# Will this change to a Trainium2 kernel pass its check?

The kernel runs 3 model parts in a row (electra, cnx2, lstm) on the 8 cores of one Trainium2 chip. It is written with Tile and Bass and kept as a source tree under src/, which a build step joins into one file. The check builds it, runs it in the instruction-level simulator with the race detector on, and compares the outputs with a reference. The source before the change passes.

## The change

~~~diff
--- a/src/cnx2/conv.py
+++ b/src/cnx2/conv.py
@@ -4,14 +4,17 @@
 from src.cnx2 import plan
 from src.cnx2.config import D, EPS, KT, PAIR, SKIP, SOURCE, TAPS
 HALVES = 2
+STREAM_KB = (2400, 2400)
 def conv(env, b, w, win):
-    out = []
+    out, first = [], None
     for half in range(HALVES):
         u = env.bank(plan.CONV[half], [128, 384], F32, f"c{b}_u{half}")
         for i in range(3):
             k = 3 * half + i
-            chain(env.nc, u[0:PAIR, 128 * i:128 * i + 128], [(win[:, SOURCE[b][k], SKIP + j:SKIP + j + PAIR], w.diag[:, k, j, :]) for j in range(TAPS)])
+            one = chain(env.nc, u[0:PAIR, 128 * i:128 * i + 128], [(win[:, SOURCE[b][k], SKIP + j:SKIP + j + PAIR], w.diag[:, k, j, :]) for j in range(TAPS)])
+            first = first or one
         out.append(u[0:PAIR, :])
+    env.stream.go(STREAM_KB[b], after=first)
     return out
 def norm(env, b, w, u):
     nc = env.nc
--- a/src/cnx2/down.py
+++ b/src/cnx2/down.py
@@ -10,7 +10,7 @@
         y = env.bank(plan.DOWN[g], [128, 3, PAIR], F32, f"c{b}_y{g}")
         for i in range(3):
             m = 3 * g + i
-            chain(nc, y[:, i, :], [(w.down[:, k, 128 * m:128 * m + 128], hid[:, k, :]) for k in range(MT)])
+            chain(nc, y[:, i, :], [(w.down[k][:, 128 * m:128 * m + 128], hid[:, k, :]) for k in range(MT)])
         for i in range(3):
             m = 3 * g + i
             if g == 0:
--- a/src/cnx2/grn.py
+++ b/src/cnx2/grn.py
@@ -2,14 +2,16 @@
 from src.common.consts import ALU, F32, HALF0, HALF1
 from src.cnx2 import plan
 from src.cnx2.config import GRN_EPS, HID, MT
+STREAM_KB = 1200
 def share(env, ss, every):
     env.ex.gather([(every[:], ss[:], "R p m -> S p R m", {})], [every[:]])
 def factor(env, b, w, every):
     nc, c = env.nc, env.c
     g = env.tile(f"c_g{b}", [128, 96], F32)
     size, root, f, rsum, den = g[:, 0:24], g[:, 24:48], g[:, 48:60], g[:, 60:61], g[:, 61:62]
-    nc.vector.tensor_reduce(out=size.rearrange("p (h m) -> p h m", h=2), in_=every[:].rearrange("p (q h) m -> p h m q", h=2),
+    arrived = nc.vector.tensor_reduce(out=size.rearrange("p (h m) -> p h m", h=2), in_=every[:].rearrange("p (q h) m -> p h m q", h=2),
                             axis=mybir.AxisListType.X, op=ALU.add)
+    env.stream.go(STREAM_KB, after=arrived)
     nc.scalar.activation(out=root, in_=size, func=mybir.ActivationFunctionType.Sqrt, accum_out=rsum)
     tot = env.bank(plan.GRN, [128, 1], F32, f"c{b}_tot")
     nc.tensor.matmul(out=tot[:], lhsT=c.ones_f[:], rhs=rsum, start=True, stop=True)
--- a/src/cnx2/loads.py
+++ b/src/cnx2/loads.py
@@ -8,11 +8,17 @@
     w, I = Block(), lambda n: env.ins[f"cnx2_{n}{b}"]
     vectors = [("taps", I("taps").rearrange("j d -> (j d)"))] + [(n, I(n)) for n in ("grn", "g_a", "b_a", "b_down", "ls", "b_up")]
     w.rows = Rows(env, f"c_rows{b}", vectors)
-    env.stream.load(w.rows.loads())
-    w.up, w.down = env.tile(f"c_wup{b}", [128, KT, HALF], BF16), env.tile(f"c_wdn{b}", [128, MT, D], BF16)
-    up, down = I("w_up").rearrange("(k p) n -> p k n", p=128), I("w_down").rearrange("(k p) n -> p k n", p=128)
-    env.stream.load([(w.up, w.up[:, k, s], up[:, k, s]) for k in range(KT) for s in (slice(0, HALF // 2), slice(HALF // 2, HALF))])
-    env.stream.load([(w.down, w.down[:, k, :], down[:, k, :]) for k in range(MT)])
+    add = env.stream.add
+    add(w.rows.loads())
+    w.up, w.down = [], []
+    for k in range(0, KT, 2):
+        t = env.tile(f"c_wup{b}{k}", [128, 2, HALF], BF16)
+        w.up += [t[:, i, :] for i in range(2)]
+        add([(t, t[:, i, s], I("w_up")[128 * (k + i):128 * (k + i) + 128, s]) for i in range(2) for s in (slice(0, HALF // 2), slice(HALF // 2, HALF))])
+    for k in range(0, MT, 4):
+        t = env.tile(f"c_wdn{b}{k}", [128, 4, D], BF16)
+        w.down += [t[:, i, :] for i in range(4)]
+        add([(t, t[:, i, :], I("w_down")[128 * (k + i):128 * (k + i) + 128, :]) for i in range(4)])
     return w
 def columns(env, b, w):
     w.rows.columns(env.tile(f"c_cols{b}", [128, w.rows.n], F32), plan.VECS)
--- a/src/cnx2/plan.py
+++ b/src/cnx2/plan.py
@@ -4,7 +4,7 @@
     SLOTS += [
         Slot(f"c_ssall{_b}", 384, "load", f"down{_b}"),
         Slot(f"c_po{_b}", 1248, "load", f"down{_b}"), Slot(f"c_pr{_b}", 1248, "load", f"down{_b}"),
-        Slot(f"c_wup{_b}", 18432, "load", f"up{_b}"), Slot(f"c_wdn{_b}", 18432, "load", f"down{_b}"),
+        *(Slot(f"c_wup{_b}{k}", 6144, "load", f"up{_b}") for k in range(0, 6, 2)), *(Slot(f"c_wdn{_b}{k}", 6144, "load", f"down{_b}") for k in range(0, 12, 4)),
         Slot(f"c_rows{_b}", 256, "load", f"up{_b}"),
         Slot(f"c_cols{_b}", 384, "load", f"down{_b}"), Slot(f"c_bl{_b}", 32, "load", f"down{_b}"),
         Slot(f"c_diag{_b}", 10752, "load", f"conv{_b}"),
--- a/src/cnx2/up.py
+++ b/src/cnx2/up.py
@@ -14,7 +14,7 @@
         for i in range(GROUP):
             m = GROUP * g + i
             c = slice(128 * m, 128 * m + 128)
-            chain(nc, p[:, i, :], [w.rows.on_partitions("b_up", m, PAIR)] + [(w.up[:, k, c], h[:, k, :]) for k in range(KT)])
+            chain(nc, p[:, i, :], [w.rows.on_partitions("b_up", m, PAIR)] + [(w.up[k][:, c], h[:, k, :]) for k in range(KT)])
         nc.scalar.activation(out=hid[:, GROUP * g:GROUP * g + GROUP, :], in_=p[:], func=GELU)
         for m in range(GROUP * g, GROUP * g + GROUP):
             nc.vector.scalar_tensor_tensor(out=junk[:], in0=hid[:, m, :], scalar=1.0, in1=hid[:, m, :], op0=ALU.mult, op1=ALU.mult,
--- a/src/common/mm.py
+++ b/src/common/mm.py
@@ -1,5 +1,7 @@
 def chain(nc, out, pairs, start=True, stop=True):
-    n = len(pairs)
+    n, first = len(pairs), None
     for i, (lhsT, rhs) in enumerate(pairs):
-        nc.tensor.matmul(out=out, lhsT=lhsT, rhs=rhs, start=start and i == 0, stop=stop and i == n - 1, skip_group_check=not start)
+        one = nc.tensor.matmul(out=out, lhsT=lhsT, rhs=rhs, start=start and i == 0, stop=stop and i == n - 1, skip_group_check=not start)
+        first = first or one
+    return first
 
--- a/src/common/stream.py
+++ b/src/common/stream.py
@@ -1,17 +1,34 @@
+from collections import deque
+from math import prod
+from concourse import mybir
 RING = 16
+WAIT = mybir.DependencyInfo(mybir.DependencyClass.Sync, mybir.DependencyReason.DATA)
 class Stream:
     def __init__(self, tc):
         self.tc, self.n = tc, 0
         self.ring = [tc.alloc_semaphore(f"stream{i}") for i in range(RING)]
+        self.queue, self.after = deque(), None
     def load(self, loads, queue=None):
-        queue = queue or self.tc.nc.sync
-        if queue is self.tc.nc.gpsimd:
-            sem = self.tc.alloc_semaphore(f"stream_pool{self.n}")
+        tc = self.tc
+        queue = queue or tc.nc.sync
+        if queue is tc.nc.gpsimd:
+            sem = tc.alloc_semaphore(f"stream_pool{self.n}")
         else:
             sem = self.ring[self.n % RING]
         self.n += 1
         tiles = list({id(t): t for t, _, _ in loads}.values())
-        with self.tc.tile_critical(name=f"stream{self.n}", done={(sem, 16 * len(loads)): tiles}):
+        with tc.tile_critical(name=f"stream{self.n}", done={(sem, 16 * len(loads)): tiles}):
+            if self.after is not None and queue is tc.nc.sync:
+                tc.add_manual_dep(tc.active_crit_inst, self.after.ins.name, WAIT, reason="the stream stands still until here")
+                self.after = None
             for _, dst, src in loads:
                 queue.dma_start(out=dst, in_=src).then_inc(sem, 16)
+    def add(self, loads):
+        self.queue.append(loads)
+    def go(self, kb=1 << 20, after=None):
+        self.after = after
+        while self.queue and kb > 0:
+            group = self.queue.popleft()
+            kb -= sum(prod(dst.shape) for _, dst, _ in group) * 2 / 1024
+            self.load(group)
 
--- a/src/electra/ffn.py
+++ b/src/electra/ffn.py
@@ -11,7 +11,7 @@
         h = env.bank(plan.UP[g], [128, m1 - m0, OWN], F32, f"e_h{g}")
         for m in range(m0, m1):
             c = slice(128 * m, 128 * m + 128)
-            chain(nc, h[:, m - m0, :], [w.rows.on_partitions("b_up", m, OWN)] + [(w.wup[:, k, c], x1T[:, k, :]) for k in range(KT)])
+            chain(nc, h[:, m - m0, :], [w.rows.on_partitions("b_up", m, OWN)] + [(w.wup[k][:, c], x1T[:, k, :]) for k in range(KT)])
         nc.scalar.activation(out=hid[:, m0:m1, :], in_=h[:], func=GELU)
     env.preload(mybir.ActivationFunctionType.Sqrt)
     return hid
--- a/src/electra/loads.py
+++ b/src/electra/loads.py
@@ -23,18 +23,26 @@
     load([(w.first, w.first[0:1, 0:E], row("b_q")), (w.first, w.first[0:1, E:2 * E], row("b_k")), (w.first, w.first[1:2, 0:E], row("b_v"))], queue=nc.gpsimd)
     return w
 def second(env, w):
-    I = lambda n: env.ins["electra_" + n]
+    I, add, load = lambda n: env.ins["electra_" + n], env.stream.add, env.stream.load
+    wo = env.tile("e_wo", [128, KT, D], BF16)
+    w.wo = [wo[:, k, :] for k in range(KT)]
+    load([(wo, wo[16 * r:16 * r + 16, :, :], I("w_o")[64 * r:64 * r + 64, :].rearrange("(k p) n -> p k n", p=16)) for r in range(8)])
+    w.rows = Rows(env, "e_rows", [(n, I(n)) for n in (*NORMS, "b_o", "b_up", "b_down")])
+    load(w.rows.loads())
+    w.wup, w.wdn = [], []
+    for k in range(KT):
+        t = env.tile(f"e_wup{k}", [128, HID], BF16)
+        w.wup.append(t[:])
+        load([(t, t[:, s], I("w_up")[128 * k:128 * k + 128, s]) for s in (slice(0, HID // 2), slice(HID // 2, HID))])
+    pid = env.c.rank()
     w.xr = env.tile("e_xr", [OWN, D], BF16)
-    w.wo, w.wup, w.wdn = env.tile("e_wo", [128, KT, D], BF16), env.tile("e_wup", [128, KT, HID], BF16), env.tile("e_wdn", [128, HT, D], BF16)
-    w.rows = Rows(env, "e_rows", [(n, I(n)) for n in (*NORMS, "b_o", "b_up", "b_down")])
-    load, up, down = env.stream.load, I("w_up").rearrange("(k p) n -> p k n", p=128), I("w_down").rearrange("(k p) n -> p k n", p=128)
-    load([(w.wo, w.wo[16 * r:16 * r + 16, :, :], I("w_o")[64 * r:64 * r + 64, :].rearrange("(k p) n -> p k n", p=16)) for r in range(8)])
-    load(w.rows.loads())
-    load([(w.wup, w.wup[:, k, s], up[:, k, s]) for k in range(KT) for s in (slice(0, HID // 2), slice(HID // 2, HID))])
-    pid = env.c.rank()
     load([(w.xr, w.xr[0:LOW, :], I("x")[bass.ds(pid * LOW, LOW), :]), (w.xr, w.xr[LOW:OWN, :], I("x")[bass.ds(pid * HIGH + SPLIT, HIGH), :])])
     env.c.per_core(env.stream)
-    load([(w.wdn, w.wdn[:, k:k + 2, :], down[:, k:k + 2, :]) for k in range(0, HT, 2)])
+    down = I("w_down").rearrange("(k p) n -> p k n", p=128)
+    for k in range(0, HT, 4):
+        t = env.tile(f"e_wdn{k}", [128, 4, D], BF16)
+        w.wdn += [t[:, i, :] for i in range(4)]
+        add([(t, t[:, i:i + 2, :], down[:, k + i:k + i + 2, :]) for i in (0, 2)])
 def vectors(env, w):
     nc = env.nc
     w.rows.columns(env.tile("e_cols", [128, w.rows.n], F32), plan.VECS)
--- a/src/electra/plan.py
+++ b/src/electra/plan.py
@@ -8,7 +8,7 @@
     Slot("e_mixK", 640, "load", "proj"),
     Slot("e_y0lo", 2048, "load", "down0"), Slot("e_y0hi", 4096, "load", "down0"),
     Slot("e_xr", 1024, "load", "proj"), Slot("e_wo", 4096, "load", "proj"),
-    Slot("e_wup", 16384, "load", "ffn"), Slot("e_wdn", 16384, "load", "ffn"),
+    *(Slot(f"e_wup{k}", 4096, "load", "ffn") for k in range(4)), *(Slot(f"e_wdn{k}", 4096, "load", "ffn") for k in range(0, 16, 4)),
     *(Slot(f"e_s{n}", 1024, "load", "hand") for n in ("g_a", "b_a", "g_m", "b_m")),
     Slot("e_qT", 1280, "attend", "mix"), Slot("e_kT", 1280, "attend", "mix"), Slot("e_val", 640, "attend", "mix"),
     *(Slot(f"e_p{a}", 1280, "attend", "mix") for a in range(TT)),
--- a/src/electra/proj.py
+++ b/src/electra/proj.py
@@ -10,7 +10,7 @@
             lhsT, rhs = rows.on_columns(bias, k, OWN)
             env.nc.tensor.matmul(out=self.y[0:OWN, 128 * k:128 * k + 128], lhsT=lhsT, rhs=rhs, start=k == 0, stop=False, skip_group_check=True)
     def add(self, lhs, w, tiles):
-        chain(self.env.nc, self.y[0:OWN, :], [(lhs[:, k, :], w[:, k, :]) for k in tiles], start=False)
+        self.first = chain(self.env.nc, self.y[0:OWN, :], [(lhs[:, k, :], w[k]) for k in tiles], start=False)
         return self.y[0:OWN, :]
 def norm(env, n, y, residual, banks, gain, bias, turned):
     nc = env.nc
@@ -21,9 +21,12 @@
     rn.by_dve(z[:], v[:])
     turn_affine(env, banks, turned, z[:], OWN, KT, gain, bias, f"e_n{n}")
     return v, rn
+STREAM_KB = 4500
 def attention_output(env, w, mixK):
     pool = env.nc.gpsimd
-    y = Project(env, plan.PROJ, w.rows, "b_o", "e_y1").add(mixK, w.wo, range(KT))
+    p = Project(env, plan.PROJ, w.rows, "b_o", "e_y1")
+    y = p.add(mixK, w.wo, range(KT))
+    env.stream.go(STREAM_KB, after=p.first)
     x1T, x1 = env.tile("e_x1T", [128, KT, OWN], BF16), env.tile("e_x1", [OWN, D], F32)
     v, rn = norm(env, 1, y, w.xr[:], plan.NORM1, w.rows.col("g_a", KT), w.rows.col("b_a", KT), x1T)
     rn.by_dve(x1[:], v[:], pool)
--- a/src/lstm/gates.py
+++ b/src/lstm/gates.py
@@ -4,7 +4,7 @@
 SLOTS = ((0, 1), (2, 3, 4), (5,))
 BIAS = (4, 5, 0, 1, 2, 3)
 def stationary(w, small, slot, k):
-    return small[:, k, 128 * slot:128 * slot + 128] if slot < 2 else w[:, k, slot - 2, 0:A]
+    return small[:, k, 128 * slot:128 * slot + 128] if slot < 2 else w[k][:, slot - 2, 0:A]
 class Gates:
     def __init__(self, env, pair):
         self.env, self.pair = env, pair
--- a/src/lstm/loads.py
+++ b/src/lstm/loads.py
@@ -6,9 +6,8 @@
 class Weights:
     pass
 def gates(env):
-    w, pid, I, load = Weights(), env.c.pid, lambda n: env.ins["lstm_" + n], env.stream.load
+    w, pid, I, load = Weights(), env.c.pid, lambda n: env.ins["lstm_" + n], env.stream.add
     w.h0, w.c0 = env.tile("l_start", [SEQ, D], BF16), env.tile("l_c0", [SEQ, OWN], BF16)
-    w.wi, w.wb = env.tile("l_wi", [128, KT, GATES, OWN], BF16), env.tile("l_wb", [128, KT, GATES, OWN], BF16)
     w.rows = Rows(env, "l_rows", [("b_in", I("b_in")[0:6 * 128])] + [(n, I(n)) for n in ("b_o", "b_mup", "b_mdown", "g_m", "b_m")])
     env.nc.gpsimd.memset(w.rows.t[:, :], 0.0)
     rest = w.rows.loads(skip=("b_in",))
@@ -18,26 +17,41 @@
           (t, t[4:6, :].rearrange("q (h c) -> q h c", h=2), bias.rearrange("(q h) n -> q h n", h=2)[:, :, bass.ds(pid * OWN + A, B)]), *rest])
     cols = [bass.ds(pid * OWN + D * g, OWN) for g in range(GATES)]
     w_in = I("w_in").rearrange("(k p) n -> p k n", p=128)
-    half = KT // 2
-    load([(w.wi, w.wi[:, k:k + half, g, :], w_in[:, k:k + half, c]) for k in (0, half) for g, c in enumerate(cols)])
+    w.wi, w.wb = [], []
     back = I("w_back").rearrange("(r n) c -> r n c", r=8)
     head, tail = back[:, 0:A, :].rearrange("r p n -> p r n"), back[:, A:OWN, :].rearrange("r (k p) n -> k r p n", p=16)
-    load([(w.wb, w.wb[:, 0:KA, g, :], head[:, :, c]) for g, c in enumerate(cols)] +
-         [(w.wb, w.wb[:, KA + k, g, :], tail[k][:, :, c]) for k in range(KT - KA) for g, c in enumerate(cols)])
+    for n, out in (("i", w.wi), ("b", w.wb)):
+        for k in range(0, KT, 4):
+            t = env.tile(f"l_w{n}{k}", [128, 4, GATES, OWN], BF16)
+            out += [t[:, i, :, :] for i in range(4)]
+            if n == "i":
+                load([(t, t[:, :, g, :], w_in[:, k:k + 4, c]) for g, c in enumerate(cols)])
+            elif k < KA:
+                load([(t, t[:, :, g, :], head[:, k:k + 4, c]) for g, c in enumerate(cols)])
+            else:
+                load([(t, t[:, i, g, :], tail[i][:, :, c]) for i in range(4) for g, c in enumerate(cols)])
     return w
 def split(env, w):
     w.wiB, w.wbB = (env.tile(f"l_w{n}B", [128, KT, GATES * B], BF16) for n in "ib")
     for to, of in ((w.wiB, w.wi), (w.wbB, w.wb)):
-        env.nc.vector.tensor_copy(out=to[:].rearrange("p k (g n) -> p k g n", g=GATES), in_=of[:, :, :, A:OWN])
+        for k in range(KT):
+            env.nc.vector.tensor_copy(out=to[:, k, :].rearrange("p (g n) -> p g n", g=GATES), in_=of[k][:, :, A:OWN])
 def post(env, w):
-    I, load = lambda n: env.ins["lstm_" + n], env.stream.load
-    w.o, w.up, w.down = env.tile("l_wo", [128, KT, OWN], BF16), env.tile("l_wup", [128, KT, HOWN], BF16), env.tile("l_wdn", [128, HT, D], BF16)
+    I, load = lambda n: env.ins["lstm_" + n], env.stream.add
+    w.o = env.tile("l_wo", [128, KT, OWN], BF16)
     w_o = I("w_o").rearrange("(r n) c -> r n c", r=8)
     tail = w_o[:, A:OWN, :].rearrange("r (k p) c -> k r p c", p=16)
     load([(w.o, w.o[:, 0:KA, :], w_o[:, 0:A, :].rearrange("r p c -> p r c"))] + [(w.o, w.o[:, KA + k, :], tail[k]) for k in range(KT - KA)])
-    up, down = I("w_mup").rearrange("(k p) n -> p k n", p=128), I("w_mdown").rearrange("(k p) n -> p k n", p=128)
-    load([(w.up, w.up[:, k:k + 4, :], up[:, k:k + 4, :]) for k in range(0, KT, 4)])
-    load([(w.down, w.down[:, k, :], down[:, k, :]) for k in range(HT)])
+    w.up, w.down = [], []
+    up = I("w_mup").rearrange("(k p) n -> p k n", p=128)
+    for k in range(0, KT, 4):
+        t = env.tile(f"l_wup{k}", [128, 4, HOWN], BF16)
+        w.up += [t[:, i, :] for i in range(4)]
+        load([(t, t[:, i:i + 2, :], up[:, k + i:k + i + 2, :]) for i in (0, 2)])
+    for k in range(HT):
+        t = env.tile(f"l_wdn{k}", [128, D], BF16)
+        w.down.append(t[:])
+        load([(t, t[:, s], I("w_mdown")[128 * k:128 * k + 128, s]) for s in (slice(0, D // 2), slice(D // 2, D))])
 def selector(env, w):
     v, w.sel = env.tile("l_selv", [128, XT, OWN], F32), env.tile("l_sel", [128, XT, OWN], BF16)
     env.nc.gpsimd.iota(v[:], pattern=[[-128, XT], [1, OWN]], base=0, channel_multiplier=-1, allow_small_or_imprecise_dtypes=True)
@@ -51,8 +65,8 @@
     y = env.bank(plan.START, [128, HT], F32, "l_bgp")
     for m in range(HT):
         for k in range(KT):
-            nc.tensor.matmul(out=y[:, m:m + 1], lhsT=w.up[:, k, 128 * m:128 * m + 128], rhs=b[:, k:k + 1], start=k == 0, stop=k == KT - 1)
+            nc.tensor.matmul(out=y[:, m:m + 1], lhsT=w.up[k][:, 128 * m:128 * m + 128], rhs=b[:, k:k + 1], start=k == 0, stop=k == KT - 1)
     nc.vector.tensor_tensor(out=w.bg[:, 0:HT], in0=y[:], in1=w.rows.col("b_mup", HT), op=ALU.add)
     for k in range(KT):
-        nc.vector.tensor_scalar(out=w.wg[:, k, :], in0=w.up[:, k, :], scalar1=w.rows.col("g_m", i=k), scalar2=None, op0=ALU.mult)
+        nc.vector.tensor_scalar(out=w.wg[:, k, :], in0=w.up[k], scalar1=w.rows.col("g_m", i=k), scalar2=None, op0=ALU.mult)
 
--- a/src/lstm/mlp.py
+++ b/src/lstm/mlp.py
@@ -31,7 +31,7 @@
     for n in range(3):
         s = slice(512 * n, 512 * n + 512)
         y = env.bank(plan.POST[(n + 1) % 2], [128, 512], F32, f"l_yp{b}{n}")
-        chain(nc, y[:], [(hid[:, k, :], w.down[:, k, s]) for k in range(HT)])
+        chain(nc, y[:], [(hid[:, k, :], w.down[k][:, s]) for k in range(HT)])
         (nc.scalar.copy if n == 1 else nc.vector.tensor_copy)(out=part[:, s], in_=y[:])
     env.ex.scatter(dst[:], part[:], "R (S j) c -> S (R j) c", j=T // 8)
 
--- a/src/lstm/plan.py
+++ b/src/lstm/plan.py
@@ -1,11 +1,11 @@
 from src.common.arena import Slot
 from src.lstm.config import BATCHES
 SLOTS = [
-    Slot("l_wi", 18432, "conv0", "recur"), Slot("l_wb", 18432, "conv0", "recur"), Slot("l_wiB", 6144, "up1", "recur"), Slot("l_wbB", 6144, "up1", "recur"),
+    *(Slot(f"l_w{n}{k}", 6144, "conv0", "recur") for n in "ib" for k in (0, 4, 8)), Slot("l_wiB", 6144, "up1", "recur"), Slot("l_wbB", 6144, "up1", "recur"),
     Slot("l_rows", 256, "conv0", "tail"), Slot("l_cols", 192, "conv0", "tail"),
     Slot("l_start", 3072, "conv0", "pass"), Slot("l_startp", 3072, "conv0", "pass"), Slot("l_c0", 384, "conv0", "pass"),
     Slot("l_s0", 768, "conv0", "recur"), Slot("l_cell", 256, "conv0", "recur"),
-    Slot("l_wo", 4608, "conv0", "tail"), Slot("l_wup", 9216, "conv0", "tail"), Slot("l_wdn", 9216, "conv0", "tail"),
+    Slot("l_wo", 4608, "conv0", "tail"), *(Slot(f"l_wup{k}", 3072, "conv0", "tail") for k in (0, 4, 8)), *(Slot(f"l_wdn{k}", 3072, "conv0", "tail") for k in range(3)),
     Slot("l_wg", 9216, "up1", "tail"), Slot("l_bg", 64, "up1", "tail"),
     Slot("l_selv", 4608, "up0", "up0"), Slot("l_sel", 2304, "up0", "tail"),
     Slot("l_trail", 9216, "pass", "tail"),
--- a/src/schedule.py
+++ b/src/schedule.py
@@ -41,19 +41,21 @@
     c_loads.columns(env, 1, w[1])
     c_loads.diagonals(env, 1, w[1])
     x = block(env, 0, w[0], sh.win, sh.win, sh)
+    window.add_own(env, x, sh.po[0])
     down.merge(env, sh.po[0], sh.pr[0], halo=True)
-    window.add_own(env, x, sh.po[0])
     env.fill("dve")
     env.fill.warm(8, c_plan.WARM)
     win = window.next_window(env, x, sh.po[0], sh.pr[0])
     window.keep(env, x, sh.pr[0])
+    e_hand.store(env, sh.lo, sh.hi)
     x = block(env, 1, w[1], win, x, sh)
+    window.add_own(env, x, sh.po[1])
     down.merge(env, sh.po[1], sh.pr[1], halo=False)
-    window.add_own(env, x, sh.po[1])
     s0, cell = start.start(env, wl)
     l_loads.split(env, wl)
     env.preload(SIGMOID)
     x2 = window.output(env, x, sh.pr[1])
+    env.stream.go()
     c_hand.publish(env, x2, sh.xT)
     return x2, s0, cell
 def run(tc, ins, outs):
@@ -69,11 +71,11 @@
         with exchange.opened(tc, sh.all(), 12) as env.ex:
             e_loads.second(env, we)
             wc = [c_loads.load(env, b) for b in range(2)]
+            wl = l_loads.gates(env)
+            l_loads.post(env, wl)
+            env.stream.go(2500)
             electra(env, we, wc[0], sh)
             env.c.selectors()
-            e_hand.store(env, sh.lo, sh.hi)
-            wl = l_loads.gates(env)
-            l_loads.post(env, wl)
             l_loads.selector(env, wl)
             x2, s0, cell = cnx2(env, wc, wl, sh)
             c_hand.collect(env, c_hand.rows(env, x2), sh.y1c)
~~~

## Review

The change defers loads into a queue that stream.go releases and moves e_hand.store and window.add_own in src/schedule.py. In what order does the source before the change issue these calls, and where do they sit relative to the loads?

~~~text
$ cat -n src/schedule.py | sed -n '1,80p'
1	from concourse import mybir
2	from src.cnx2 import conv, down, grn, hand as c_hand, loads as c_loads, up, window
3	from src.common import exchange
4	from src.common.arena import Arena
5	from src.common.consts import Consts, SLOTS
6	from src.common.env import Env
7	from src.common.fill import Fill
8	from src.common.stream import Stream
9	from src.electra import attend, ffn, hand as e_hand, loads as e_loads, mix, plan as e_plan, proj
10	from src.cnx2 import plan as c_plan
11	from src.lstm import loads as l_loads, plan as l_plan, recur, start
12	from src.shared import Shared
13	EXP, SQRT, SIGMOID = (getattr(mybir.ActivationFunctionType, n) for n in ("Exp", "Sqrt", "Sigmoid"))
14	def electra(env, w, wc, sh):
15	    env.fill.warm(9, e_plan.WARM)
16	    mixed = mix.mix(env, w, *attend.queries(env, w))
17	    mix.to_tokens(env, mixed, sh.mixK)
18	    env.preload(SQRT)
19	    e_loads.vectors(env, w)
20	    c_loads.columns(env, 0, wc)
21	    c_loads.diagonals(env, 0, wc)
22	    env.fill("dve", 20)
23	    env.fill.warm(9, e_plan.WARM)
24	    x1T, x1 = proj.attention_output(env, w, sh.mixK)
25	    yT, v, rn = e_hand.finish(env, w, ffn.up(env, w, x1T), x1)
26	    window.fill(env, yT, sh.win)
27	    e_hand.collect(env, e_hand.rows(env, w, v, rn), sh.lo, sh.hi)
28	    env.fill.warm(8, e_plan.WARM)
29	def block(env, b, w, win, x, sh):
30	    h = conv.norm(env, b, w, conv.conv(env, b, w, win))
31	    x = window.residual(env, b, w, x, halo=b == 0)
32	    hid, ss = up.up(env, b, w, h)
33	    grn.share(env, ss, sh.ss[b])
34	    env.fill("dve", 12)
35	    env.fill.warm(8, c_plan.WARM)
36	    grn.scale(env, hid, grn.factor(env, b, w, sh.ss[b]))
37	    env.fill("dve", 14)
38	    down.down(env, b, w, hid, sh.po[b])
39	    return x
40	def cnx2(env, w, wl, sh):
41	    c_loads.columns(env, 1, w[1])
42	    c_loads.diagonals(env, 1, w[1])
43	    x = block(env, 0, w[0], sh.win, sh.win, sh)
44	    down.merge(env, sh.po[0], sh.pr[0], halo=True)
45	    window.add_own(env, x, sh.po[0])
46	    env.fill("dve")
47	    env.fill.warm(8, c_plan.WARM)
48	    win = window.next_window(env, x, sh.po[0], sh.pr[0])
49	    window.keep(env, x, sh.pr[0])
50	    x = block(env, 1, w[1], win, x, sh)
51	    down.merge(env, sh.po[1], sh.pr[1], halo=False)
52	    window.add_own(env, x, sh.po[1])
53	    s0, cell = start.start(env, wl)
54	    l_loads.split(env, wl)
55	    env.preload(SIGMOID)
56	    x2 = window.output(env, x, sh.pr[1])
57	    c_hand.publish(env, x2, sh.xT)
58	    return x2, s0, cell
59	def run(tc, ins, outs):
60	    nc = tc.nc
61	    with tc.sbuf_pool(name="arena", bufs=1) as sbuf, tc.psum_pool(name="banks", bufs=1) as psum, tc.manual_schedule():
62	        arena = Arena(sbuf, psum, [*SLOTS, *e_plan.SLOTS, *c_plan.SLOTS, *l_plan.SLOTS])
63	        env = Env(tc, nc, ins, outs, arena, Stream(tc))
64	        env.fill = Fill(env)
65	        env.c = Consts(nc, arena)
66	        env.preload(EXP)
67	        we = e_loads.first(env)
68	        sh = Shared(env)
69	        with exchange.opened(tc, sh.all(), 12) as env.ex:
70	            e_loads.second(env, we)
71	            wc = [c_loads.load(env, b) for b in range(2)]
72	            electra(env, we, wc[0], sh)
73	            env.c.selectors()
74	            e_hand.store(env, sh.lo, sh.hi)
75	            wl = l_loads.gates(env)
76	            l_loads.post(env, wl)
77	            l_loads.selector(env, wl)
78	            x2, s0, cell = cnx2(env, wc, wl, sh)
79	            c_hand.collect(env, c_hand.rows(env, x2), sh.y1c)
80	            c_hand.store(env, sh.y1c)
~~~

src/schedule.py line 75 builds lstm tiles after electra, which the change moves ahead. How does the arena place a slot and what does it wait for when bytes are reused?

~~~text
$ cat -n src/common/arena.py | sed -n '1,80p'
1	from dataclasses import dataclass
2	STAGES = ("load", "attend", "mix", "proj", "ffn", "hand", "conv0", "up0", "down0", "conv1", "up1", "down1", "pass", "recur", "tail", "end")
3	ALIGN, LIMIT = 64, 208 * 1024
4	BANK = 2048
5	@dataclass(frozen=True)
6	class Slot:
7	    name: str
8	    nbytes: int
9	    first: str
10	    last: str
11	    @property
12	    def life(self):
13	        return STAGES.index(self.first), STAGES.index(self.last)
14	def place(slots):
15	    placed, where = [], {}
16	    for s in slots:
17	        assert s.name not in where, f"two slots {s.name}"
18	        a, b = s.life
19	        size = -(-s.nbytes // ALIGN) * ALIGN
20	        busy = sorted((o, o + n) for o, n, (x, y) in placed if x <= b and a <= y)
21	        at = 0
22	        for lo, hi in busy:
23	            if at + size <= lo:
24	                break
25	            at = max(at, hi)
26	        assert at + size <= LIMIT, f"{s.name}: no room for {size} bytes from {s.first} to {s.last}"
27	        placed.append((at, size, (a, b)))
28	        where[s.name] = at
29	    return where
30	class Arena:
31	    def __init__(self, sbuf, psum, slots):
32	        self.sbuf, self.psum = sbuf, psum
33	        self.slots = {s.name: s for s in slots}
34	        self.where = place(slots)
35	        self.n_banks = 0
36	    def tile(self, name, shape, dtype):
37	        n = nbytes(shape, dtype)
38	        assert n <= self.slots[name].nbytes, f"{name}: {n} bytes in a slot of {self.slots[name].nbytes}"
39	        return self.sbuf.tile(list(shape), dtype, name=name, tag=name, offset=self.where[name])
40	    def bank(self, bank, shape, dtype, name):
41	        assert nbytes(shape, dtype) + bank * BANK <= 8 * BANK, name
42	        self.n_banks += 1
43	        return self.psum.tile(list(shape), dtype, name=name, tag=f"{name}_{self.n_banks}", offset=bank * BANK)
44	def nbytes(shape, dtype):
45	    n = 2 if "16" in str(dtype) else 4
46	    for d in shape[1:]:
47	        n *= d
48	    return n
~~~

src/common/arena.py lines 14 to 29 place slots first fit in list order by stage lifetimes, and line 39 hands that offset to the pool, with no wait visible there. Which electra slots exist, with which sizes and stages, so that offsets can be computed?

~~~text
$ cat -n src/electra/plan.py | sed -n '1,60p'
1	from src.common.arena import Slot
2	from src.electra.config import TT
3	SLOTS = [
4	    *(Slot(f"e_in{a}", 1024, "load", "attend") for a in range(TT)),
5	    Slot("e_wqk", 1024, "load", "attend"), Slot("e_wv", 512, "load", "attend"), Slot("e_first", 256, "load", "attend"),
6	    Slot("e_xT", 5120, "load", "attend"),
7	    Slot("e_rows", 256, "load", "ffn"), Slot("e_cols", 192, "load", "hand"),
8	    Slot("e_mixK", 640, "load", "proj"),
9	    Slot("e_y0lo", 2048, "load", "down0"), Slot("e_y0hi", 4096, "load", "down0"),
10	    Slot("e_xr", 1024, "load", "proj"), Slot("e_wo", 4096, "load", "proj"),
11	    Slot("e_wup", 16384, "load", "ffn"), Slot("e_wdn", 16384, "load", "ffn"),
12	    *(Slot(f"e_s{n}", 1024, "load", "hand") for n in ("g_a", "b_a", "g_m", "b_m")),
13	    Slot("e_qT", 1280, "attend", "mix"), Slot("e_kT", 1280, "attend", "mix"), Slot("e_val", 640, "attend", "mix"),
14	    *(Slot(f"e_p{a}", 1280, "attend", "mix") for a in range(TT)),
15	    Slot("e_pT", 6400, "attend", "mix"), Slot("e_sm", 64, "attend", "mix"),
16	    Slot("e_mix", 1280, "mix", "proj"),
17	    Slot("e_v1", 2048, "proj", "ffn"), Slot("e_z1", 1024, "proj", "ffn"), Slot("e_x1T", 640, "proj", "ffn"),
18	    Slot("e_x1", 2048, "proj", "ffn"), Slot("e_n1", 64, "proj", "ffn"),
19	    Slot("e_hid", 2560, "ffn", "ffn"),
20	    Slot("e_v2", 2048, "hand", "conv0"), Slot("e_z2", 1024, "hand", "conv0"), Slot("e_yT", 640, "hand", "conv0"),
21	    Slot("e_zf", 2048, "hand", "conv0"), Slot("e_y0", 1024, "hand", "up0"), Slot("e_n2", 64, "hand", "conv0"),
22	]
23	TURN = (0, 1)
24	QK = (2, 3)
25	V = 2
26	SCORES = (4, 6)
27	MIX = (2, 3)
28	VECS, SPREAD, WARM = 1, (4, 5, 6, 7), 0
29	PROJ, NORM1, UP, DOWN, NORM2 = 4, (5, 6), (7, 0, 1), 2, (3, 4)
~~~

The electra slots are in src/electra/plan.py. Which cnx2 slots follow them in the list order of src/schedule.py line 62, with which sizes and stages?

~~~text
$ cat -n src/cnx2/plan.py | sed -n '1,60p'
1	from src.common.arena import Slot
2	SLOTS = [Slot("c_win0", 832, "load", "down0"), Slot("c_xT", 4608, "load", "tail"), Slot("c_y1c", 6144, "load", "recur")]
3	for _b in range(2):
4	    SLOTS += [
5	        Slot(f"c_ssall{_b}", 384, "load", f"down{_b}"),
6	        Slot(f"c_po{_b}", 1248, "load", f"down{_b}"), Slot(f"c_pr{_b}", 1248, "load", f"down{_b}"),
7	        Slot(f"c_wup{_b}", 18432, "load", f"up{_b}"), Slot(f"c_wdn{_b}", 18432, "load", f"down{_b}"),
8	        Slot(f"c_rows{_b}", 256, "load", f"up{_b}"),
9	        Slot(f"c_cols{_b}", 384, "load", f"down{_b}"), Slot(f"c_bl{_b}", 32, "load", f"down{_b}"),
10	        Slot(f"c_diag{_b}", 10752, "load", f"conv{_b}"),
11	        Slot(f"c_n{_b}", 128, f"conv{_b}", f"conv{_b}"), Slot(f"c_z{_b}", 1536, f"conv{_b}", f"conv{_b}"),
12	        Slot(f"c_h{_b}", 1152, f"conv{_b}", f"up{_b}"), Slot(f"c_hid{_b}", 2304, f"up{_b}", f"down{_b}"),
13	        Slot(f"c_junk{_b}", 192, f"up{_b}", f"up{_b}"), Slot(f"c_ss{_b}", 64, f"up{_b}", f"down{_b}"),
14	        Slot(f"c_g{_b}", 384, f"up{_b}", f"down{_b}"),
15	        Slot(f"c_x{_b}", 2496, f"conv{_b}", f"down{_b}"),
16	    ]
17	SLOTS += [Slot("c_win1", 1248, "down0", "conv1"), Slot("c_x2", 1152, "down1", "recur"), Slot("c_y1", 1536, "pass", "recur")]
18	CONV, NORM, UP, GRN, DOWN, VECS, ROWS, WARM = (0, 1), (2, 3), (4, 5, 6), 7, (0, 1), 3, 2, 3
~~~

The electra and cnx2 slots are known from their plan files. Which lstm slots close the list, and which of them carry the stage conv0 although the change makes their tiles before electra?

~~~text
$ cat -n src/lstm/plan.py | sed -n '1,60p'
1	from src.common.arena import Slot
2	from src.lstm.config import BATCHES
3	SLOTS = [
4	    Slot("l_wi", 18432, "conv0", "recur"), Slot("l_wb", 18432, "conv0", "recur"), Slot("l_wiB", 6144, "up1", "recur"), Slot("l_wbB", 6144, "up1", "recur"),
5	    Slot("l_rows", 256, "conv0", "tail"), Slot("l_cols", 192, "conv0", "tail"),
6	    Slot("l_start", 3072, "conv0", "pass"), Slot("l_startp", 3072, "conv0", "pass"), Slot("l_c0", 384, "conv0", "pass"),
7	    Slot("l_s0", 768, "conv0", "recur"), Slot("l_cell", 256, "conv0", "recur"),
8	    Slot("l_wo", 4608, "conv0", "tail"), Slot("l_wup", 9216, "conv0", "tail"), Slot("l_wdn", 9216, "conv0", "tail"),
9	    Slot("l_wg", 9216, "up1", "tail"), Slot("l_bg", 64, "up1", "tail"),
10	    Slot("l_selv", 4608, "up0", "up0"), Slot("l_sel", 2304, "up0", "tail"),
11	    Slot("l_trail", 9216, "pass", "tail"),
12	    *(Slot(f"l_a{i}", 768, "recur", "recur") for i in range(2)), *(Slot(f"l_t{i}", 1024, "recur", "recur") for i in range(2)),
13	    *(Slot(f"l_h{i}", 128, "recur", "recur") for i in range(2)),
14	]
15	for _b in range(len(BATCHES)):
16	    SLOTS += [Slot(f"l_x{_b}", 3072, "pass", "tail"), Slot(f"l_xst{_b}", 192, "pass", "tail"), Slot(f"l_got{_b}", 3072, "pass", "tail"),
17	              Slot(f"l_out{_b}", 3072, "pass", "tail")]
18	for _b in range(2):
19	    SLOTS += [Slot(f"l_xo{_b}", 384, "recur", "tail"), Slot(f"l_xos{_b}", 64, "recur", "tail"), Slot(f"l_n{_b}", 64, "recur", "tail"),
20	              Slot(f"l_z{_b}", 3072, "recur", "tail"), Slot(f"l_zT{_b}", 3072, "recur", "tail"), Slot(f"l_hid{_b}", 768, "recur", "tail"),
21	              Slot(f"l_part{_b}", 3072, "recur", "tail"), Slot(f"l_y{_b}", 3072, "recur", "tail")]
22	GATE_BANKS = ((0, 1, 2), (3, 4, 5))
23	POST = (6, 7)
24	START, VECS = 6, 7
~~~

Which slots does src/common/consts.py put at the head of the arena list?

~~~text
$ cat -n src/common/consts.py | sed -n '1,80p'
1	import numpy as np
2	from concourse import bass, mybir
3	from src.common.arena import Slot
4	BF16, F32 = mybir.dt.bfloat16, mybir.dt.float32
5	N_CORES = 8
6	ALU = mybir.AluOpType
7	HALF0, HALF1, SEL_OFF, RANK, LEFT, RIGHT = range(6)
8	ROWS01, CORE_COLS = 8, 40
9	SLOTS = [Slot("ones", 1024, "load", "end"), Slot("eye", 256, "load", "end"), Slot("ones_f", 512, "load", "end"),
10	         Slot("core", 160, "load", "end"), Slot("small", 64, "load", "end"), Slot("rows01", 64, "load", "end")]
11	def core_table():
12	    t = np.zeros((N_CORES, 128, CORE_COLS), np.float32)
13	    p, j = np.arange(128)[:, None], np.arange(16)[None, :]
14	    for r in range(N_CORES):
15	        t[r, :, HALF0] = 1.0 - r % 2
16	        t[r, :, HALF1] = r % 2
17	        t[r, :, SEL_OFF] = 192.0 * (r % 4)
18	        t[r, :, RANK] = r
19	        t[r, :, LEFT] = float(r >= 2)
20	        t[r, :, RIGHT] = float(r < 6)
21	        t[r, :, ROWS01:ROWS01 + 16] = p == 16 * r + j
22	        t[r, :, ROWS01 + 16:ROWS01 + 32] = p % 16 == j
23	    return t
24	class Consts:
25	    def __init__(self, nc, arena):
26	        self.nc, self.arena = nc, arena
27	        ones = arena.tile("ones", [128, 512], BF16)
28	        nc.gpsimd.memset(ones[:], 1.0)
29	        self.ones = ones
30	        self.eye = arena.tile("eye", [128, 128], BF16)
31	        nc.gpsimd.affine_select(out=self.eye[:], in_=ones[:, 0:128], pattern=[[-1, 128]], compare_op=ALU.is_equal,
32	                                fill=0.0, base=0, channel_multiplier=1)
33	        self.small = arena.tile("small", [128, 8], F32)
34	        for at, value in ((0, -0.5), (1, 1e-5), (2, 1e-6)):
35	            nc.vector.memset(self.small[:, at:at + 1], value)
36	        self.ones_f = arena.tile("ones_f", [128, 128], F32)
37	        nc.vector.memset(self.ones_f[:], 1.0)
38	    def rank(self):
39	        self.pid = self.nc.sync.partition_id()
40	        return self.pid
41	    def per_core(self, stream):
42	        self.core = self.arena.tile("core", [128, CORE_COLS], F32)
43	        table = self.nc.inline_tensor(core_table(), name="core_table")
44	        stream.load([(self.core, self.core[:], table[bass.ds(self.pid, 1), :, :].rearrange("o p c -> (o p) c"))])
45	        self.rows01 = self.arena.tile("rows01", [128, 32], BF16)
46	    def selectors(self):
47	        self.nc.gpsimd.tensor_copy(out=self.rows01[:], in_=self.core[:, ROWS01:CORE_COLS])
48	    def rows_of(self, T):
49	        assert T == 128
50	        return self.rows01[:, 0:16], self.rows01[:, 16:32]
51	    def scalar(self, col, rows=128):
52	        return self.core[0:rows, col:col + 1]
53	    def minus_half(self, rows):
54	        return self.small[0:rows, 0:1]
55	    def eps(self, value, rows):
56	        return self.small[0:rows, {1e-5: 1, 1e-6: 2}[value]:][:, 0:1]
~~~

The slots show l_rows and l_start staged from conv0 while the change makes their tiles before electra, over bytes that attend or proj slots may hold. Which documents describe tiles with an explicit offset, overlap and tag reuse?

~~~text
$ grep -rnE 'offset=|overlap|same bytes|earlier tile|released' docs
(library or docs, not printed)
~~~

Tile offsets are described in docs/trainium-docs/programming-models/02-tile.md from line 46 on; the opening ties waits to the first write of a tile. What exactly is the rule for a tile's first write?

~~~text
$ cat -n docs/trainium-docs/programming-models/02-tile.md | sed -n '26,84p'
(library or docs, not printed)
~~~

The page says of tiles placed with offset= that the first write of one waits for the last use of those whose writes came before on the same bytes, so the order of the writes matters. In src/lstm/loads.py, which writes of gates run at once when moved before electra, and which go into the queue?

~~~text
$ cat -n src/lstm/loads.py | sed -n '1,60p'
1	from concourse import bass
2	from src.common.consts import ALU, BF16, F32, SEL_OFF
3	from src.common.vecs import Rows
4	from src.lstm import plan
5	from src.lstm.config import A, B, D, GATES, HOWN, HT, KA, KT, OWN, SEQ, XT
6	class Weights:
7	    pass
8	def gates(env):
9	    w, pid, I, load = Weights(), env.c.pid, lambda n: env.ins["lstm_" + n], env.stream.load
10	    w.h0, w.c0 = env.tile("l_start", [SEQ, D], BF16), env.tile("l_c0", [SEQ, OWN], BF16)
11	    w.wi, w.wb = env.tile("l_wi", [128, KT, GATES, OWN], BF16), env.tile("l_wb", [128, KT, GATES, OWN], BF16)
12	    w.rows = Rows(env, "l_rows", [("b_in", I("b_in")[0:6 * 128])] + [(n, I(n)) for n in ("b_o", "b_mup", "b_mdown", "g_m", "b_m")])
13	    env.nc.gpsimd.memset(w.rows.t[:, :], 0.0)
14	    rest = w.rows.loads(skip=("b_in",))
15	    bias, t = I("b_in").rearrange("(g n) -> g n", g=GATES), w.rows.t
16	    load([(w.h0, w.h0[:], I("h0")[:, :]), (w.c0, w.c0[:], I("c0")[:, bass.ds(pid * OWN, OWN)])])
17	    load([(t, t[0:4, :], bias[:, bass.ds(pid * OWN, A)]),
18	          (t, t[4:6, :].rearrange("q (h c) -> q h c", h=2), bias.rearrange("(q h) n -> q h n", h=2)[:, :, bass.ds(pid * OWN + A, B)]), *rest])
19	    cols = [bass.ds(pid * OWN + D * g, OWN) for g in range(GATES)]
20	    w_in = I("w_in").rearrange("(k p) n -> p k n", p=128)
21	    half = KT // 2
22	    load([(w.wi, w.wi[:, k:k + half, g, :], w_in[:, k:k + half, c]) for k in (0, half) for g, c in enumerate(cols)])
23	    back = I("w_back").rearrange("(r n) c -> r n c", r=8)
24	    head, tail = back[:, 0:A, :].rearrange("r p n -> p r n"), back[:, A:OWN, :].rearrange("r (k p) n -> k r p n", p=16)
25	    load([(w.wb, w.wb[:, 0:KA, g, :], head[:, :, c]) for g, c in enumerate(cols)] +
26	         [(w.wb, w.wb[:, KA + k, g, :], tail[k][:, :, c]) for k in range(KT - KA) for g, c in enumerate(cols)])
27	    return w
28	def split(env, w):
29	    w.wiB, w.wbB = (env.tile(f"l_w{n}B", [128, KT, GATES * B], BF16) for n in "ib")
30	    for to, of in ((w.wiB, w.wi), (w.wbB, w.wb)):
31	        env.nc.vector.tensor_copy(out=to[:].rearrange("p k (g n) -> p k g n", g=GATES), in_=of[:, :, :, A:OWN])
32	def post(env, w):
33	    I, load = lambda n: env.ins["lstm_" + n], env.stream.load
34	    w.o, w.up, w.down = env.tile("l_wo", [128, KT, OWN], BF16), env.tile("l_wup", [128, KT, HOWN], BF16), env.tile("l_wdn", [128, HT, D], BF16)
35	    w_o = I("w_o").rearrange("(r n) c -> r n c", r=8)
36	    tail = w_o[:, A:OWN, :].rearrange("r (k p) c -> k r p c", p=16)
37	    load([(w.o, w.o[:, 0:KA, :], w_o[:, 0:A, :].rearrange("r p c -> p r c"))] + [(w.o, w.o[:, KA + k, :], tail[k]) for k in range(KT - KA)])
38	    up, down = I("w_mup").rearrange("(k p) n -> p k n", p=128), I("w_mdown").rearrange("(k p) n -> p k n", p=128)
39	    load([(w.up, w.up[:, k:k + 4, :], up[:, k:k + 4, :]) for k in range(0, KT, 4)])
40	    load([(w.down, w.down[:, k, :], down[:, k, :]) for k in range(HT)])
41	def selector(env, w):
42	    v, w.sel = env.tile("l_selv", [128, XT, OWN], F32), env.tile("l_sel", [128, XT, OWN], BF16)
43	    env.nc.gpsimd.iota(v[:], pattern=[[-128, XT], [1, OWN]], base=0, channel_multiplier=-1, allow_small_or_imprecise_dtypes=True)
44	    env.nc.vector.tensor_scalar(out=w.sel[:], in0=v[:], scalar1=env.c.scalar(SEL_OFF), scalar2=0.0, op0=ALU.add, op1=ALU.is_equal)
45	def fold_norm(env, w):
46	    nc = env.nc
47	    w.rows.columns(env.tile("l_cols", [128, w.rows.n], F32), plan.VECS)
48	    w.wg, w.bg = env.tile("l_wg", [128, KT, HOWN], BF16), env.tile("l_bg", [128, 16], F32)
49	    b = w.bg[:, 4:10].bitcast(BF16)
50	    nc.vector.tensor_copy(out=b, in_=w.rows.col("b_m", KT))
51	    y = env.bank(plan.START, [128, HT], F32, "l_bgp")
52	    for m in range(HT):
53	        for k in range(KT):
54	            nc.tensor.matmul(out=y[:, m:m + 1], lhsT=w.up[:, k, 128 * m:128 * m + 128], rhs=b[:, k:k + 1], start=k == 0, stop=k == KT - 1)
55	    nc.vector.tensor_tensor(out=w.bg[:, 0:HT], in0=y[:], in1=w.rows.col("b_mup", HT), op=ALU.add)
56	    for k in range(KT):
57	        nc.vector.tensor_scalar(out=w.wg[:, k, :], in0=w.up[:, k, :], scalar1=w.rows.col("g_m", i=k), scalar2=None, op0=ALU.mult)
~~~

Line 13 of src/lstm/loads.py memsets w.rows.t at once, and the change leaves it immediate. Where is the tile e_qT made and first written, in src/electra/attend.py, relative to the moved memset of w.rows.t?

~~~text
$ cat -n src/electra/attend.py | sed -n '1,60p'
1	from src.common.consts import ALU, BF16, F32
2	from src.common.mm import chain
3	from src.common.norms import transposes
4	from src.electra import plan
5	from src.electra.config import E, KT, SCALE, TOKENS, TT
6	FIRST = 384
7	def tile_of_x(env, w, xT, a):
8	    tp = env.bank(plan.TURN[a % 2], [128, KT, 128], BF16, f"e_xtp{a}")
9	    transposes(env.nc, tp, w.x[a][:], 128, KT, env.c.eye)
10	    copy = env.nc.scalar.copy if a % 2 else env.nc.vector.tensor_copy
11	    copy(out=xT[:, :, 128 * a:128 * a + 128], in_=tp[:])
12	def queries(env, w):
13	    nc, pick = env.nc, env.c.eye[0:2, 0:1].broadcast_to([2, 128])
14	    xT = env.tile("e_xT", [128, KT, TOKENS], BF16)
15	    qT, kT = env.tile("e_qT", [E, TOKENS], BF16), env.tile("e_kT", [E, TOKENS], BF16)
16	    banks = [env.bank(plan.QK[0], [128, FIRST], F32, "e_qk0"), env.bank(plan.QK[1], [128, TOKENS - FIRST], F32, "e_qk1")]
17	    def project(a):
18	        y, at = banks[a // 3], 128 * (a % 3)
19	        chain(nc, y[:, at:at + 128], [(w.first[:], pick)] + [(w.wqk[:, k, :], xT[:, k, 128 * a:128 * a + 128]) for k in range(KT)])
20	    for a in range(TT):
21	        tile_of_x(env, w, xT, a)
22	        if a >= 2:
23	            project(a - 2)
24	    nc.vector.tensor_scalar(out=qT[:, 0:FIRST], in0=banks[0][0:E, :], scalar1=SCALE, scalar2=None, op0=ALU.mult)
25	    nc.vector.tensor_copy(out=kT[:, 0:FIRST], in_=banks[0][E:2 * E, :])
26	    project(TT - 2)
27	    project(TT - 1)
28	    nc.scalar.mul(out=qT[:, FIRST:], in_=banks[1][0:E, :], mul=SCALE)
29	    nc.scalar.copy(out=kT[:, FIRST:], in_=banks[1][E:2 * E, :])
30	    return xT, qT, kT
31	def values(env, w, xT):
32	    nc, pick = env.nc, env.c.eye[0:2, 1:2].broadcast_to([2, 128])
33	    val, vp = env.tile("e_val", [128, TT, E], BF16), env.bank(plan.V, [128, TT, E], F32, "e_vp")
34	    for b in range(TT):
35	        chain(nc, vp[:, b, :], [(pick, w.first[:, 0:E])] + [(xT[:, k, 128 * b:128 * b + 128], w.wv[:, k, :]) for k in range(KT)])
36	    nc.scalar.copy(out=val[:], in_=vp[:])
37	    return val
~~~

Lines 15 and 24 of src/electra/attend.py make and first write e_qT. The offsets need the value of TT, and the tile behind Rows matters. What is TT, and where is the tile of Rows read?

~~~text
$ grep -rnE '^[A-Z, ]*(TT|KT|HT|MT|HALF|HID|D)\b.* = |class Rows|class Shared|e_qT|l_rows|\.rows\b' src
src/electra/proj.py:26:    y = Project(env, plan.PROJ, w.rows, "b_o", "e_y1").add(mixK, w.wo, range(KT))
src/electra/proj.py:28:    v, rn = norm(env, 1, y, w.xr[:], plan.NORM1, w.rows.col("g_a", KT), w.rows.col("b_a", KT), x1T)
src/electra/config.py:1:TOKENS, D, HEADS, E, HID = 640, 512, 8, 64, 2048
src/electra/config.py:2:KT, HT, TT = D // 128, HID // 128, TOKENS // 128
src/electra/config.py:7:EIGHT = ("core_a", "core_b", "hbm")
src/electra/hand.py:7:    y = Project(env, plan.DOWN, w.rows, "b_down", "e_y2").add(hid, w.wdn, range(HT))
src/electra/hand.py:11:    v, rn = norm(env, 2, y, x1[:], plan.NORM2, w.rows.col("g_m", KT), w.rows.col("b_m", KT), yT)
src/electra/plan.py:13:    Slot("e_qT", 1280, "attend", "mix"), Slot("e_kT", 1280, "attend", "mix"), Slot("e_val", 640, "attend", "mix"),
src/electra/plan.py:28:VECS, SPREAD, WARM = 1, (4, 5, 6, 7), 0
src/electra/ffn.py:14:            chain(nc, h[:, m - m0, :], [w.rows.on_partitions("b_up", m, OWN)] + [(w.wup[:, k, c], x1T[:, k, :]) for k in range(KT)])
src/electra/loads.py:29:    w.rows = Rows(env, "e_rows", [(n, I(n)) for n in (*NORMS, "b_o", "b_up", "b_down")])
src/electra/loads.py:32:    load(w.rows.loads())
src/electra/loads.py:40:    w.rows.columns(env.tile("e_cols", [128, w.rows.n], F32), plan.VECS)
src/electra/loads.py:46:            lhsT, rhs = w.rows.on_columns(n, k, OWN)
src/electra/attend.py:15:    qT, kT = env.tile("e_qT", [E, TOKENS], BF16), env.tile("e_kT", [E, TOKENS], BF16)
src/cnx2/down.py:8:    nc, ls = env.nc, w.rows.col("ls", KT)
src/cnx2/grn.py:18:    nc.vector.tensor_tensor(out=f, in0=f, in1=w.rows.col("grn", MT), op=ALU.mult)
src/cnx2/config.py:1:TOKENS, D, HID, TAPS, BLOCKS = 384, 768, 3072, 7, 2
src/cnx2/config.py:2:KT = D // 128
src/cnx2/config.py:3:HALF = HID // 2
src/cnx2/config.py:4:MT = HALF // 128
src/cnx2/config.py:8:MID, LEFT, RIGHT = slice(HALO, HALO + PAIR), slice(0, HALO), slice(HALO + PAIR, WINDOW)
src/cnx2/conv.py:24:    turn_affine(env, plan.NORM, h, z[:], PAIR, KT, w.rows.col("g_a", KT), w.rows.col("b_a", KT), f"c{b}_n")
src/cnx2/up.py:17:            chain(nc, p[:, i, :], [w.rows.on_partitions("b_up", m, PAIR)] + [(w.up[:, k, c], h[:, k, :]) for k in range(KT)])
src/cnx2/loads.py:10:    w.rows = Rows(env, f"c_rows{b}", vectors)
src/cnx2/loads.py:11:    env.stream.load(w.rows.loads())
src/cnx2/loads.py:18:    w.rows.columns(env.tile(f"c_cols{b}", [128, w.rows.n], F32), plan.VECS)
src/cnx2/loads.py:20:    env.nc.gpsimd.tensor_tensor(out=w.bl[:], in0=w.rows.col("b_down", KT), in1=w.rows.col("ls", KT), op=ALU.mult)
src/cnx2/loads.py:24:        env.nc.vector.tensor_scalar(out=w.diag[:, k, j, :], in0=env.c.eye[:], scalar1=w.rows.col("taps", i=j * KT + k), scalar2=None, op0=ALU.mult)
src/schedule.py:13:EXP, SQRT, SIGMOID = (getattr(mybir.ActivationFunctionType, n) for n in ("Exp", "Sqrt", "Sigmoid"))
src/schedule.py:27:    e_hand.collect(env, e_hand.rows(env, w, v, rn), sh.lo, sh.hi)
src/schedule.py:79:            c_hand.collect(env, c_hand.rows(env, x2), sh.y1c)
src/common/vecs.py:2:class Rows:
src/common/norms.py:6:        self.nc, self.c, self.t, self.rows, self.eps = nc, consts, tile, rows, eps
src/common/norms.py:8:        return self.t[0:self.rows, i:i + n]
src/common/norms.py:17:            nc.scalar.activation(out=self.col(2), in_=self.col(1), func=ACT.Sqrt, bias=self.c.eps(self.eps, self.rows))
src/common/norms.py:21:            nc.gpsimd.tensor_tensor(out=self.col(2), in0=self.col(2), in1=self.c.minus_half(self.rows), op=ALU.pow)
src/shared.py:4:class Shared:
src/lstm/gates.py:17:                lhsT, rhs = w.rows.on_partitions("b_in", BIAS[c], 2 * SEQ)
src/lstm/config.py:1:STEPS, SEQ, D, HID = 12, 32, 1536, 3072
(56 lines in all)
~~~

e_qT at 63360 to 64640 and l_rows at 64384 share bytes. The semaphore question remains: the ring of 16 in src/common/stream.py is reused by more groups than before. Does the page docs/trainium-docs/programming-models/02-tile.md allow one semaphore in several sections?

~~~text
$ cat -n docs/trainium-docs/programming-models/02-tile.md | sed -n '116,162p'
(library or docs, not printed)
~~~

The page lets sections with done= share a semaphore: values count from the section's entry, and an increment of a listed semaphore is held back as long as the section before it has not reached its full count. And src/lstm/gates.py line 17 reads w.rows in the recurrence. An open question for the check is whether the memset of l_rows, now ahead of electra, closes a cycle with e_qT.

## Verdict

1. The change calls l_loads.gates before electra. Its loads are queued, but the gpsimd memset of w.rows.t (src/lstm/loads.py line 13) stays immediate.
2. src/lstm/plan.py still starts l_rows at conv0, so src/common/arena.py line 20 lets it share bytes with electra slots. First fit gives e_qT 63360 to 64640 (the 1280 bytes after e_sb_m, which ends at 63360) and l_rows 64384 to 64640, after l_wbB (58240 + 6144 = 64384).
3. Before, electra wrote and used e_qT first, and the memset waited for its last use.
4. Now the memset comes first. The Tile page makes the first write of e_qT (src/electra/attend.py line 24) wait for the last use of l_rows. Its reads come in the lstm part, for example in fold_norm (src/lstm/loads.py line 47) and in the recurrence (src/lstm/gates.py line 17), behind attention. This cycle weighs most: deadlock.
5. Semaphores: ring reuse is closed by the done= rule, whereby an increment of a listed semaphore waits for the previous section's count.
6. Placement: the split slots keep their sums (3 x 6144 = 18432, 3 x 3072 = 9216), so the limit holds.
7. The e_hand.store move was not read, so it stays open but weighs less.

Forecast: deadlock.

## The check

~~~text
tile_stack_electra_cnx2_lstm.py: 40 modules, 1298 lines
E   concourse.bass_interp.DeadlockException: Deadlock detected!
E   Tile e_qT_325 (needed by I-374, InstTensorScalarPtr from src/electra/attend.py:24) is waiting for a slot of tag 'e_qT' (without tag= or offset=, a tile's tag is its name) of pool 'arena' (bufs=1); live tiles on the bytes of that tag's free slots: l_rows_262.
E   If tiles on the same bytes must be live at the same time, give one of them other bytes, for example with offset= or a larger ring window.
Core 0 deadlocked waiting for tile slot e_qT_325 (space=SB, bytes=163840, tag=Some("e_qT_arena_95")) in I-374
Core 0 deadlocked waiting for tile slot e_qT_325 (space=SB, bytes=163840, tag=Some("e_qT_arena_95")) in I-386
(cores stuck: [0]; every core's waits and its program are in check.log)
1 failed
~~~

## Finding the cause

The check refused the build: e_qT waits for its slot while l_rows is live on its bytes. The e_hand.store move was left open. Which tiles does store in src/electra/hand.py use, and do any share bytes with tiles that block 0 or next_window writes first in the changed order?

~~~text
$ cat -n src/electra/hand.py | sed -n '1,50p'
1	from src.common.consts import BF16, F32
2	from src.common.norms import affine_rows
3	from src.electra import plan
4	from src.electra.config import D, HIGH, HT, KT, LOW, OWN, SPLIT
5	from src.electra.proj import Project, norm
6	def finish(env, w, hid, x1):
7	    y = Project(env, plan.DOWN, w.rows, "b_down", "e_y2").add(hid, w.wdn, range(HT))
8	    env.fill("dve")
9	    env.fill.warm(6, plan.WARM)
10	    yT = env.tile("e_yT", [128, KT, OWN], BF16)
11	    v, rn = norm(env, 2, y, x1[:], plan.NORM2, w.rows.col("g_m", KT), w.rows.col("b_m", KT), yT)
12	    return yT, v, rn
13	def rows(env, w, v, rn):
14	    zf, y0 = env.tile("e_zf", [OWN, D], F32), env.tile("e_y0", [OWN, D], BF16)
15	    rn.by_dve(zf[:], v[:], env.nc.gpsimd)
16	    affine_rows(env.nc.gpsimd, zf[:], zf[:], w.spread["g_m"][:], w.spread["b_m"][:])
17	    env.nc.gpsimd.tensor_copy(out=y0[:], in_=zf[:])
18	    return y0
19	def collect(env, y0, lo, hi):
20	    def routes(r):
21	        a, b = 32 * (r % 4), 48 * (r % 2)
22	        return [(0, [(lo[a:a + LOW, r // 4, :], y0[0:LOW, :]), (hi[b:b + HIGH, r // 2, :], y0[LOW:OWN, :])])]
23	    env.ex.send(routes, lambda r: [lo[:], hi[:]])
24	def store(env, lo, hi):
25	    out = env.outs[0]
26	    env.nc.sync.dma_start(out=out[0:SPLIT, :].rearrange("(i p) d -> p i d", p=128), in_=lo[:])
27	    env.nc.sync.dma_start(out=out[SPLIT:, :].rearrange("(i p) d -> p i d", p=96), in_=hi[:])
~~~

Lines 24 to 27 of src/electra/hand.py show store reading only lo and hi, the slots e_y0lo and e_y0hi up to 21376, so block 0 and next_window do not write on them by the computed offsets. Is giving l_rows bytes from stage load enough for the build and the run?

The message names e_qT, needed by the tensor_scalar of src/electra/attend.py line 24, waiting for its slot while l_rows is live on its bytes. The change to src/schedule.py calls l_loads.gates before electra. The loads of gates are queued, but the memset of w.rows.t in src/lstm/loads.py line 13 is still issued at once, so l_rows is written before e_qT. src/lstm/plan.py line 5 still starts the slot of l_rows at conv0, so the arena puts it at 64384 to 64640, inside e_qT at 63360 to 64640. The write of e_qT waits for the last use of l_rows, which comes in the lstm part, behind attention. The wait never ends.

~~~diff
--- a/src/lstm/plan.py
+++ b/src/lstm/plan.py
@@ -2,7 +2,7 @@
 from src.lstm.config import BATCHES
 SLOTS = [
     *(Slot(f"l_w{n}{k}", 6144, "conv0", "recur") for n in "ib" for k in (0, 4, 8)), Slot("l_wiB", 6144, "up1", "recur"), Slot("l_wbB", 6144, "up1", "recur"),
-    Slot("l_rows", 256, "conv0", "tail"), Slot("l_cols", 192, "conv0", "tail"),
+    Slot("l_rows", 256, "load", "tail"), Slot("l_cols", 192, "conv0", "tail"),
     Slot("l_start", 3072, "conv0", "pass"), Slot("l_startp", 3072, "conv0", "pass"), Slot("l_c0", 384, "conv0", "pass"),
     Slot("l_s0", 768, "conv0", "recur"), Slot("l_cell", 256, "conv0", "recur"),
     Slot("l_wo", 4608, "conv0", "tail"), *(Slot(f"l_wup{k}", 3072, "conv0", "tail") for k in (0, 4, 8)), *(Slot(f"l_wdn{k}", 3072, "conv0", "tail") for k in range(3)),
~~~

The build likely accepts the kernel and the check passes. l_rows moves to 193536, behind c_diag1, and shares bytes with no other slot; the l_wup and l_wdn slots then end at 193536 + 256 + 6 x 3072 = 212224, below the limit of 212992.

~~~text
tile_stack_electra_cnx2_lstm.py: 40 modules, 1298 lines
Relative error of output 0 in the simulator: 2.967e-03
Relative error of output 1 in the simulator: 4.979e-03
Relative error of output 2 in the simulator: 6.088e-03
1 passed
~~~

## Why

The changed src/schedule.py calls l_loads.gates before electra. Its loads are queued, but the memset of l_rows is issued at once, while its slot in src/lstm/plan.py still began at conv0, on bytes that e_qT also holds. By 02-tile.md, the first write of a tile placed with offset= waits for the last use of tiles written earlier on its bytes. The lstm part reads l_rows behind electra, so the write of e_qT at src/electra/attend.py line 24 waited without end and the build stopped. With the first stage of that slot set to load and nothing else changed, the check passed.

The memset ahead of electra failed with the slot of l_rows starting at conv0 and held with it starting at load; before the change, the memset behind electra held with the slot from conv0.

Read before the verdict: src/schedule.py:1-80, src/common/arena.py:1-80, src/electra/plan.py:1-60, src/cnx2/plan.py:1-60, src/lstm/plan.py:1-60, src/common/consts.py:1-80, docs/trainium-docs/programming-models/02-tile.md:26-84, src/lstm/loads.py:1-60, src/electra/attend.py:1-60, docs/trainium-docs/programming-models/02-tile.md:116-162.
